# Will this change to a Trainium2 kernel pass its check?

The kernel runs 3 model parts in a row (tinystar, lstm, stablelm) on the 8 cores of one Trainium2 chip. It is written with Tile and Bass and kept as a source tree under src/, which a build step joins into one file. The check builds it, runs it in the instruction-level simulator with the race detector on, and compares the outputs with a reference. The source before the change passes.

## The change

~~~diff
--- a/src/common/consts.py
+++ b/src/common/consts.py
@@ -2,7 +2,7 @@
 from src.common.order import Section
 from src.common.types import BF16, F32, P, Act, Alu
 class Consts:
-    def __init__(self, lanes, arena):
+    def __init__(self, lanes, arena, first):
         nc = lanes.nc
         region = arena.region("const")
         self.ident = region.take("ident", [P, P], BF16)
@@ -16,6 +16,7 @@
         self.spark = region.take("spark", [P, 1], F32)
         self.loaded = lanes.dma("consts")
         with Section(lanes, "consts") as s:
+            first(s, self)
             n = s.pool.mark(nc.gpsimd.iota(count[:], [[1, 8]], base=0, channel_multiplier=0, allow_small_or_imprecise_dtypes=True))
             s.sp.wait(s.pool, n)
             s.load(self.loaded, self.core[:], count[:, bass.ds(self.pid, 1)], self.core, count)
--- a/src/duet.py
+++ b/src/duet.py
@@ -2,6 +2,7 @@
 from src.common.order import Section
 from src.common.types import Act
 from src.lstm import cell, project, start, steps
+from src.lstm.config import EARLY
 from src.stablelm import attend, heads, load, output
 class Duet:
     def __init__(self, lanes, arena, c, ls, sl, keys, stream, exchange):
@@ -40,14 +41,14 @@
     def pieces(self):
         low, high = (0, 1), (2, 3)
         return (
-            (self.pump(2), self.second_drive, self.own_inputs(0), self.by_step(2), self.by_step(3), self.drive(1, low), self.turn(4)),
-            (self.pump(2), self.own_inputs(1), self.drive(1, high), self.turn(5)),
-            (self.pump(2), self.project(0), self.first_rows, self.by_step(4), self.by_step(5), self.drive(2, low), self.turn(3)),
-            (self.pump(2), self.own_inputs(2), self.drive(2, high), self.statistics, self.turn(5)),
-            (self.pump(2), self.by_step(6), self.by_step(7), self.drive(3, low), self.turned, self.turn(3)),
-            (self.pump(2), self.own_inputs(3), self.drive(3, high), self.qkv(0), self.turn(5)),
-            (self.pump(2), self.project(1), self.qkv(1), self.turn(4)),
-            (self.pump(2), self.project(2), self.qkv(2), self.rotate),
+            (self.pump(3), self.second_drive, self.own_inputs(0), self.by_step(2), self.by_step(3), self.drive(1, low), self.turn(4)),
+            (self.pump(3), self.own_inputs(1), self.drive(1, high), self.turn(5)),
+            (self.pump(3), self.project(0), self.first_rows, self.by_step(4), self.by_step(5), self.drive(2, low), self.turn(4)),
+            (self.pump(3), self.own_inputs(2), self.drive(2, high), self.statistics, self.turn(5)),
+            (self.pump(3), self.by_step(6), self.by_step(7), self.drive(3, low), self.turned, self.turn(4)),
+            (self.pump(3), self.own_inputs(3), self.drive(3, high), self.qkv(0), self.turn(5)),
+            (self.pump(3), self.project(1), self.qkv(1), self.turn(5)),
+            (self.pump(3), self.project(2), self.qkv(2), self.rotate),
         )
     def sends(self):
         ls, sl, gather = self.ls, self.sl, self.exchange.gather
@@ -56,13 +57,14 @@
         tokens = lambda: self.outputs.tokens(self.exchange, ls)
         return ((inputs(4),), (inputs(5),), (lambda: gather(sl.x[:], ls.first[:]), inputs(6)), (inputs(7),), (rows(0),), (), (rows(1),),
                 (rows(2), tokens))
-    def run(self, x, outputs):
+    def run(self, outputs):
         self.outputs = outputs
         lanes, arena, c, ls, sl = self.lanes, self.arena, self.c, self.ls, self.sl
-        start.turned(lanes, arena, c, ls, x, self.exchange)
+        for n in range(EARLY):
+            start.send_inputs(ls, self.exchange, n, hold=n == 1)
         start.start_state(lanes, arena, c, ls)
         for n, (pieces, sends) in enumerate(zip(self.pieces(), self.sends())):
-            steps.run(lanes, arena, c, ls, n, self.exchange, self.turn(3), pieces, sends)
+            steps.run(lanes, arena, c, ls, n, self.exchange, lambda s: None, pieces, sends)
             if n == 3:
                 norm.power(lanes, c, sl, self.exchange.cc.last_trigger)
         with Section(lanes, "queries") as s:
--- a/src/lstm/start.py
+++ b/src/lstm/start.py
@@ -2,26 +2,19 @@
 from src.common.order import Section
 from src.common.types import P
 from src.lstm import cell
-from src.lstm.config import EARLY, FIRST_I, FT, KT, PER, SEQS
-def turned(lanes, arena, c, p, x, exchange):
-    half = FT // 2 * P
-    with Section(lanes, "handover") as s:
-        ready = [moves.copy(s, s.act, p.y0[:, 0:half], x[0][:]), moves.copy(s, s.dve, p.y0[:, half:], x[1][:])]
-        s.done(s.act, x[0])
-        s.done(s.dve, x[1])
-        for h, lane in enumerate((s.act, s.dve)):
-            s.pe.wait(lane, ready[h])
-            n = moves.turn(s, c, arena.bank16(6 + h), [p.y0[:, (3 * h + f) * P:(3 * h + f + 1) * P] for f in range(FT // 2)])
-            lane.wait(s.pe, n)
-        for h, lane in enumerate((s.act, s.dve)):
-            src = arena.bank16(6 + h)[:, 0:half].rearrange("p (f i) -> p f i", i=P)[:, :, FIRST_I:].rearrange("p f (s b) -> p f s b", b=PER)
-            moves.copy(s, lane, p.xsend[:].rearrange("p s f b -> p f s b")[:, 3 * h:3 * h + 3], src)
-            s.done(lane, p.xsend)
-        s.done(s.act, p.y0, arena.pairs[3])
-        s.done(s.dve, p.y0, arena.pairs[3])
-        s.done(s.pe, p.y0, c.ident, arena.pairs[3])
-    for n in range(EARLY):
-        send_inputs(p, exchange, n, hold=n == 1)
+from src.lstm.config import FIRST_I, KT, PER, SEQS
+def turned(s, arena, c, p, ready):
+    out = p.xsend[:].rearrange("p s f b -> p f s b")
+    for h, (lane, first, n) in enumerate(((s.act, 0, 4), (s.dve, 4, 2))):
+        s.pe.wait(s.dve, ready[h])
+        ps = arena.bank16(6 + h)[:, 0:n * P]
+        k = moves.turn(s, c, ps, [p.y0[:, f * P:(f + 1) * P] for f in range(first, first + n)])
+        src = ps.rearrange("p (f i) -> p f i", i=P)[:, :, FIRST_I:].rearrange("p f (s b) -> p f s b", b=PER)
+        moves.copy_after(s, lane, out[:, first:first + n], src, (s.pe, k))
+        s.hand(lane, p.xsend)
+        s.done(lane, arena.pairs[3])
+    s.done(s.dve, p.y0)
+    s.done(s.pe, p.y0, c.ident, arena.pairs[3])
 def send_inputs(p, exchange, n, hold=False):
     exchange.gather(p.xt[n][:], p.xsend[:, n].rearrange("p f b -> p (f b)"), hold=hold)
 def start_state(lanes, arena, c, p):
--- a/src/schedule.py
+++ b/src/schedule.py
@@ -6,6 +6,7 @@
 from src.duet import Duet
 from src.outputs import Outputs
 from src.lstm import load as lstm_load
+from src.lstm import start as lstm_start
 from src.lstm.config import STEPS
 from src.lstm.plan import Plan as LstmPlan
 from src.stablelm import load as stablelm_load
@@ -25,15 +26,14 @@
     for load in values[12:14]:
         load.over(sl.w[2])
     w_back, w_in, h0a, h0b, c0, *rest = lstm_load.loads(ins, c, ls)
-    start = [c0.over(slots[6]), *rest, w_v.over(slots[6]), h0a.over(slots[0]), w_q.over(slots[0]), h0b.over(slots[1]), w_k.over(slots[1])]
-    wkv, w_q1, w_o1 = second[:3]
-    return [*first, wkv, *keys[0], w_q1, w_o1, *keys[1], *second[3:9], w_back, w_in, *keys[2], *keys[3], *second[9:], *keys[4], *start,
-            *(half for pair in keys[5:] for half in pair), *values, w_o]
+    start = [c0.over(slots[6]), h0a.over(slots[0]), h0b.over(slots[1]), *rest, *keys[2], w_v.over(slots[6]), w_q.over(slots[0]), w_k.over(slots[1])]
+    return [*first, *second[:4], *keys[0], *second[4:9], *keys[1], w_back, w_in, *second[9:], *start,
+            *(half for pair in keys[3:] for half in pair), *values, w_o]
 def run(tc, ins, outs):
     nc = tc.nc
     arena, lanes = Arena(nc), Lanes(tc)
     ts, ls, sl = TinystarPlan(arena), LstmPlan(arena), StablelmPlan(arena)
-    c = Consts(lanes, arena)
+    c = Consts(lanes, arena, lambda s, c: tinystar_load.first(s, ins, c, ts, lanes.dma("tokens")))
     outputs = Outputs(nc, outs, c.pid)
     stream = Stream(lanes)
     stream.add(all_loads(ins, c, ts, ls, sl))
@@ -47,8 +47,9 @@
         def before_last():
             with Section(lanes, "sl_columns") as s:
                 stablelm_load.columns(s, arena, c, sl, 4)
-        tinystar.run(lanes, arena, c, ts, stream, exchange, ins, between, before_last)
-        Duet(lanes, arena, c, ls, sl, keys, stream, exchange).run(ts.x, outputs)
+        hand_over = lambda s, ready: lstm_start.turned(s, arena, c, ls, ready)
+        tinystar.run(lanes, arena, c, ts, stream, exchange, ins, between, before_last, ls.y0, hand_over)
+        Duet(lanes, arena, c, ls, sl, keys, stream, exchange).run(outputs)
     for half in range(2):
         outputs.store_last(sl.y2all[half], half)
 
--- a/src/tinystar/config.py
+++ b/src/tinystar/config.py
@@ -5,7 +5,7 @@
 SCALE = 0.125
 NEG = -1e30
 JT = 8
-HALF = D // 2
+PARTS = (slice(0, 512), slice(512, D))
 GROUPS, PER = 3, 4
 ROWS = 32
 G_A, B_A, G_M, B_M, B_UP, B_Q, B_KV = 0, 6, 12, 18, 24, 48, 60
--- a/src/tinystar/ffn.py
+++ b/src/tinystar/ffn.py
@@ -2,23 +2,25 @@
 from src.common.order import Section
 from src.common.types import P, Act, Alu
 from src.common.warm import warm
-from src.tinystar.config import B_M, B_UP, D, EPS, G_M, HALF, KT
+from src.tinystar.config import B_M, B_UP, D, EPS, G_M, KT, PARTS
 from src.tinystar.project import normed
 UP_BANKS = (4, 5, 0, 1, 4, 5)
-def residual(s, arena, c, p, l, lhs, weights, row, ready):
-    nc, n = s.lanes.nc, 6 * len(weights)
-    for h in range(2):
-        cols, out = slice(h * HALF, (h + 1) * HALF), arena.bank(2 + h)[:, 0:HALF]
+def residual(s, arena, c, p, l, lhs, weights, row, ready, y=None):
+    nc, n, counts = s.lanes.nc, 6 * len(weights), []
+    for h, part in enumerate(PARTS):
+        out = arena.bank(2 + h)[:, 0:part.stop - part.start]
         for k in range(n):
             ready(k)
             s.arrived(s.pe, weights[k // 6])
-            nc.tensor.matmul(out, lhsT=lhs[:, k, :], rhs=weights[k // 6][:, k % 6, cols], start=k == 0, stop=False)
-        bias = p.rows[l][:, row + cols.start:row + cols.stop]
+            nc.tensor.matmul(out, lhsT=lhs[:, k, :], rhs=weights[k // 6][:, k % 6, part], start=k == 0, stop=False)
+        bias = p.rows[l][:, row + part.start:row + part.stop]
         m = s.pe.mark(nc.tensor.matmul(out, lhsT=c.ones[:, 0:P], rhs=bias, start=False, stop=True))
         s.dve.wait(s.pe, m)
-        s.dve.mark(nc.vector.tensor_tensor(p.x[h][:], p.x[h][:], out, Alu.add))
-        s.dve.wait_self()
-        s.dve.mark(nc.vector.bn_stats(p.st[:, h, :], p.x[h][:]))
+        counts.append(s.dve.mark(nc.vector.tensor_tensor(p.x[h][:] if y is None else y[:, part], p.x[h][:], out, Alu.add)))
+        if y is None:
+            s.dve.wait_self()
+            s.dve.mark(nc.vector.bn_stats(p.st[:, h, :], p.x[h][:]))
+    return counts
 def up(s, arena, p, l, weights, tiles):
     nc, groups = s.lanes.nc, []
     for g, bank in enumerate(UP_BANKS):
@@ -42,7 +44,7 @@
                                                 bias=p.vec[l][:, B_UP + t:B_UP + t + 1]))
         groups.append(n)
     return groups
-def run(lanes, arena, c, p, l, stream, loads):
+def run(lanes, arena, c, p, l, stream, loads, y=None, tail=None):
     pairs = arena.pairs
     with Section(lanes, f"out{l}") as s:
         w_o = p.slots.take()
@@ -63,10 +65,14 @@
         s.done(s.act, p.ht, p.hid, p.vec[l], pairs[0], pairs[2], pairs[3])
         stream.pump(s, loads[1])
         downs = [p.slots.take() for _ in range(4)]
-        residual(s, arena, c, p, l, p.hid, downs, D, lambda k: s.pe.wait(s.act, groups[k // 4]))
-        warm(s, arena, 0, c.ident[:], downs[3][:, 0, 0:512], 0 if l else 7)
+        counts = residual(s, arena, c, p, l, p.hid, downs, D, lambda k: s.pe.wait(s.act, groups[k // 4]), y)
+        if tail:
+            tail(s, counts)
+        else:
+            warm(s, arena, 0, c.ident[:], downs[3][:, 0, 0:512], 7)
+            norm.finish_stats(s, p, EPS)
         p.slots.free(s, *downs)
+        stream.pump(s, loads[2])
         s.done(s.pe, p.hid, p.rows[l], pairs[1], c.ident, c.ones)
-        norm.finish_stats(s, p, EPS)
         s.done(s.dve, p.ht, p.vec[l], pairs[1], pairs[3], *p.x)
 
--- a/src/tinystar/layers.py
+++ b/src/tinystar/layers.py
@@ -1,18 +1,21 @@
 from src.tinystar import attend, ffn, project, start
 from src.tinystar.config import E, LAYERS
-def run(lanes, arena, c, p, stream, exchange, ins, between, before_last):
+def run(lanes, arena, c, p, stream, exchange, ins, between, before_last, y, tail):
     gap, vectors = start.run(lanes, arena, c, p, stream, ins)
     for l in range(LAYERS):
         project.run(lanes, arena, c, p, l)
         exchange.gather(p.kvall[l][:], p.kv[:])
         if l == 0:
             start.later(lanes, arena, c, p, ins, gap, vectors)
-        attend.run(lanes, arena, c, p, l, stream, (7, 12)[l])
+        attend.run(lanes, arena, c, p, l, stream, (7, 7)[l])
         if l == 0:
             start.second_vectors(lanes, arena, c, p)
             lanes.nc.gpsimd.memset(p.qt[E:E + 1, :, :], 0.0)
             between()
         else:
             before_last()
-        ffn.run(lanes, arena, c, p, l, stream, ((1, 8), (1, 12))[l])
+        if l == 0:
+            ffn.run(lanes, arena, c, p, l, stream, (1, 7, 2))
+        else:
+            ffn.run(lanes, arena, c, p, l, stream, (1, 12, 0), y, tail)
 
--- a/src/tinystar/load.py
+++ b/src/tinystar/load.py
@@ -8,20 +8,26 @@
 def key_value_weights(ins, p, l):
     view = lambda name: ins[name][l, :, :].rearrange("(p k) n -> p k n", k=KT)
     return Load(p.wkv[l], (p.wkv[l][:, :, 0:E], view("tinystar_w_k")), (p.wkv[l][:, :, E:P], view("tinystar_w_v")))
-def vectors(s, ins, p, l, lane):
-    load = lambda out, in_: s.load(lane, out, in_, engine=None if l else s.lanes.nc.scalar)
-    for at, name in ((G_A, "g_a"), (B_A, "b_a"), (G_M, "g_m"), (B_M, "b_m")):
+def first_vectors(s, ins, p, l, lane, engine=None):
+    load = lambda out, in_: s.load(lane, out, in_, engine=engine)
+    for at, name in ((G_A, "g_a"), (B_A, "b_a")):
         load(p.vec16[l][:, at:at + KT], ins["tinystar_" + name][l, :].rearrange("(p k) -> p k", k=KT))
-    load(p.vec16[l][:, B_UP:B_Q].rearrange("p (b k) -> p b k", k=KT), ins["tinystar_b_up"][l, :].rearrange("(b p k) -> p b k", p=P, k=KT))
     heads = ins["tinystar_b_q"][l, :].rearrange("(h e) -> h e", e=E)
     for h, name in enumerate(("b_k", "b_v")):
         cols = slice(h * E, (h + 1) * E)
         load(p.vrows[l][0:HEADS, cols], heads)
         load(p.vrows[l][HEADS:HEADS + 1, cols], ins["tinystar_" + name][l:l + 1, :])
+    s.done(lane, p.vrows[l], p.vec16[l])
+def other_vectors(s, ins, p, l, lane):
+    load = lambda out, in_: s.load(lane, out, in_)
+    for at, name in ((G_M, "g_m"), (B_M, "b_m")):
+        load(p.other16[l][:, at - G_M:at - G_M + KT], ins["tinystar_" + name][l, :].rearrange("(p k) -> p k", k=KT))
+    up = ins["tinystar_b_up"][l, :].rearrange("(b p k) -> p b k", p=P, k=KT)
+    load(p.other16[l][:, B_UP - G_M:].rearrange("p (b k) -> p b k", k=KT), up)
     for h, name in enumerate(("b_o", "b_down")):
         load(p.rows[l][0:1, h * D:(h + 1) * D], ins["tinystar_" + name][l:l + 1, :])
-    s.done(lane, p.vrows[l], p.rows[l], p.vec16[l])
-def vector_columns(s, arena, c, p, l, bank, lane):
+    s.done(lane, p.rows[l], p.other16[l])
+def first_columns(s, arena, c, p, l, bank, lane):
     nc = s.lanes.nc
     n = HEADS + 1
     ps = arena.bank16(bank)[:, 0:n]
@@ -29,11 +35,14 @@
     k = s.pe.mark(nc.tensor.transpose(ps, p.vrows[l][:], c.ident[0:n, 0:n]))
     s.done(s.pe, p.vrows[l])
     s.dve.wait(lane, lane.n)
-    s.dve.mark(nc.vector.tensor_copy(p.vec[l][:, 0:B_Q], p.vec16[l][:]))
+    s.dve.mark(nc.vector.tensor_copy(p.vec[l][:, 0:G_M], p.vec16[l][:]))
     s.dve.wait(s.pe, k)
     s.dve.mark(nc.vector.tensor_scalar(p.vec[l][:, B_Q:B_KV], ps[:, 0:HEADS], SCALE, None, Alu.mult))
     s.dve.mark(nc.vector.tensor_copy(p.vec[l][:, B_KV:B_KV + 1], ps[:, HEADS:n]))
     s.done(s.dve, p.vec[l], p.vec16[l])
+def other_columns(s, p, l):
+    s.dve.mark(s.lanes.nc.vector.tensor_copy(p.vec[l][:, G_M:B_Q], p.other16[l][:]))
+    s.done(s.dve, p.vec[l], p.other16[l])
 def blocks(ins, p, l):
     view = lambda name: ins[name][l, :, :].rearrange("(p k) n -> p k n", k=KT)
     up = view("tinystar_w_up")
--- a/src/tinystar/plan.py
+++ b/src/tinystar/plan.py
@@ -1,10 +1,10 @@
 from src.common.stream import Slots
 from src.common.types import BF16, F32, P
-from src.tinystar.config import B_Q, D, E, FFN, GROUPS, JT, KT, LAYERS, VECTORS
+from src.tinystar.config import B_Q, D, E, FFN, G_M, GROUPS, JT, KT, LAYERS, PARTS, VECTORS
 class Plan:
     def __init__(self, arena):
         act = arena.region("act")
-        self.x = [act.take(f"ts_x{h}", [P, D // 2], F32) for h in range(2)]
+        self.x = [act.take(f"ts_x{h}", [P, part.stop - part.start], F32) for h, part in enumerate(PARTS)]
         self.kvall = [act.take("ts_kvall0", [P, 8, P], BF16)]
         self.wkv = [act.take("ts_wkv0", [P, KT, P], BF16)]
         act = arena.region("act", skip=12 * 1024)
@@ -33,7 +33,8 @@
         self.maskt = late.take("ts_maskt", [P, 2, P], BF16)
         self.rows = [const.take(f"ts_rows{l}", [1, 2 * D], BF16) for l in range(LAYERS)]
         self.vrows = [const.take(f"ts_vrows{l}", [VECTORS - B_Q, P], BF16) for l in range(LAYERS)]
-        self.vec16 = [const.take(f"ts_vec16{l}", [P, B_Q], BF16) for l in range(LAYERS)]
+        self.vec16 = [const.take(f"ts_vec16{l}", [P, G_M], BF16) for l in range(LAYERS)]
+        self.other16 = [const.take(f"ts_other16{l}", [P, B_Q - G_M], BF16) for l in range(LAYERS)]
         self.vec = [const.take(f"ts_vec{l}", [P, VECTORS], F32) for l in range(LAYERS)]
         ring = arena.region("ring")
         self.slots = Slots([ring.take(f"ts_w{i}", [P, 6, D], BF16) for i in range(7)])
--- a/src/tinystar/project.py
+++ b/src/tinystar/project.py
@@ -1,11 +1,10 @@
 from src.common import norm
 from src.common.order import Section
 from src.common.types import P, Act, Alu
-from src.tinystar.config import B_A, B_KV, B_Q, D, E, G_A, HALF, HEADS, KT, PER, ROWS, SCALE
+from src.tinystar.config import B_A, B_KV, B_Q, E, G_A, HEADS, KT, PARTS, PER, ROWS, SCALE
 def normed(s, arena, c, p, l, gain, bias):
     vec = p.vec[l]
-    ready = norm.centre(s, p.xn[:, 0:HALF], p.x[0][:], p)
-    ready = norm.centre(s, p.xn[:, HALF:D], p.x[1][:], p)
+    ready = max(norm.centre(s, p.xn[:, part], x[:], p) for part, x in zip(PARTS, p.x))
     tiles = []
     for h, lane in enumerate((s.dve, s.act)):
         ps = arena.bank16(6 + h)
--- a/src/tinystar/start.py
+++ b/src/tinystar/start.py
@@ -2,15 +2,17 @@
 from src.common.order import Section
 from src.common.types import F32, P, Alu
 from src.tinystar import load
-from src.tinystar.config import E, EPS, HALF, LAYERS, NEG, ROWS
+from src.tinystar.config import E, EPS, LAYERS, NEG, PARTS, ROWS
 def gaps(nc, gap):
     for g in range(P // ROWS):
         nc.gpsimd.iota(gap[ROWS * g:ROWS * (g + 1), :], [[-128, 2], [-1, 8], [-8, 16]], base=0, channel_multiplier=8,
                        allow_small_or_imprecise_dtypes=True)
-def rows_beyond(nc, p):
-    nc.gpsimd.memset(p.qt[E:P, :, :], 0.0)
-    nc.gpsimd.memset(p.kt[E:P, :, :], 1.0)
-    nc.gpsimd.memset(p.vt[:, :, E:], 1.0)
+def rows_beyond(s, p):
+    nc = s.lanes.nc
+    s.dve.mark(nc.vector.memset(p.qt[E:P, :, :], 0.0))
+    s.dve.mark(nc.vector.memset(p.kt[E:P, :, :], 1.0))
+    s.dve.mark(nc.vector.memset(p.vt[:, :, E:], 1.0))
+    s.done(s.dve, p.qt, p.kt, p.vt)
 def masks(s, arena, c, p, gap):
     nc = s.lanes.nc
     s.dve.mark(nc.vector.tensor_scalar(gap[:], gap[:], c.core[:, 0:1], 0.0, Alu.add, Alu.is_ge))
@@ -27,30 +29,32 @@
     nc = lanes.nc
     gap = arena.region("act", skip=36 * 1024).take("gap", [P, 2 * P], F32)
     gaps(nc, gap)
-    rows_beyond(nc, p)
-    tokens, vectors = lanes.dma("tokens"), [lanes.dma(f"vectors{l}") for l in range(LAYERS)]
+    vectors = [lanes.dma(f"vectors{l}") for l in range(LAYERS)]
     with Section(lanes, "start") as s:
-        load.first(s, ins, c, p, tokens)
         stream.pump(s, 2)
-        load.vectors(s, ins, p, 0, vectors[0])
-        s.dve.wait(tokens, tokens.n)
-        for h in range(2):
-            moves.copy(s, s.dve, p.x[h][:], p.xn[:, h * HALF:(h + 1) * HALF])
-        s.dve.wait_self()
-        norm.stats(s, [x[:] for x in p.x], p, EPS)
-        s.done(s.dve, p.xn, *p.x)
-        load.vector_columns(s, arena, c, p, 0, 4, vectors[0])
+        load.first_vectors(s, ins, p, 0, vectors[0], nc.scalar)
+        rows_beyond(s, p)
+        norm.stats(s, [p.xn[:, part] for part in PARTS], p, EPS)
+        for part, x in zip(PARTS, p.x):
+            moves.copy(s, s.act, x[:], p.xn[:, part])
+        s.done(s.act, p.xn, *p.x)
+        s.done(s.dve, p.xn)
+        load.first_columns(s, arena, c, p, 0, 4, vectors[0])
         s.done(s.pe, arena.pairs[2], c.ident)
         s.done(s.dve, arena.pairs[2])
     return gap, vectors
 def later(lanes, arena, c, p, ins, gap, vectors):
     with Section(lanes, "masks") as s:
         masks(s, arena, c, p, gap)
-        load.vectors(s, ins, p, 1, vectors[1])
+        load.other_vectors(s, ins, p, 0, vectors[0])
+        load.first_vectors(s, ins, p, 1, vectors[1])
+        load.other_vectors(s, ins, p, 1, vectors[1])
         s.done(s.pe, p.mask, c.ident)
 def second_vectors(lanes, arena, c, p):
     with Section(lanes, "vectors") as s:
-        load.vector_columns(s, arena, c, p, 1, 5, Arrived())
+        load.other_columns(s, p, 0)
+        load.other_columns(s, p, 1)
+        load.first_columns(s, arena, c, p, 1, 5, Arrived())
         s.done(s.pe, arena.pairs[2], c.ident)
         s.done(s.dve, arena.pairs[2])
 class Arrived:
~~~

## Review

The diff replaces s.done by s.hand on p.xsend in src/lstm/start.py, moves tinystar_load.first into the consts Section, and reorders waits. The first question is what Section, done, hand, arrived and load in src/common/order.py, imported by the hunks, do with semaphores and with Tile's order.

~~~text
$ cat -n src/common/order.py | sed -n '1,80p'
1	class Lane:
2	    def __init__(self, engine, sem):
3	        self.engine, self.sem, self.n, self.seen = engine, sem, 0, {}
4	    def mark(self, inst, by=1):
5	        inst.then_inc(self.sem, by)
6	        self.n += by
7	        return self.n
8	    def wait(self, other, n):
9	        if n > self.seen.get(other, 0):
10	            self.engine.wait_ge(other.sem, n)
11	            self.seen[other] = n
12	    def wait_self(self):
13	        self.wait(self, self.n)
14	class Lanes:
15	    def __init__(self, tc):
16	        nc = tc.nc
17	        self.tc, self.nc = tc, nc
18	        self.pe = Lane(nc.tensor, tc.alloc_semaphore("lane_pe"))
19	        self.act = Lane(nc.scalar, tc.alloc_semaphore("lane_act"))
20	        self.dve = Lane(nc.vector, tc.alloc_semaphore("lane_dve"))
21	        self.pool = Lane(nc.gpsimd, tc.alloc_semaphore("lane_pool"))
22	        self.sp = Lane(nc.sync, None)
23	        self.dmas = []
24	    def dma(self, name):
25	        lane = Lane(None, self.tc.alloc_semaphore(name))
26	        self.dmas.append(lane)
27	        return lane
28	class Section:
29	    def __init__(self, lanes, name):
30	        self.lanes, self.name, self.keys, self.credits, self.arrivals = lanes, name, {}, {}, {}
31	        self.ends, self.hands = {}, []
32	        self.pe, self.act, self.dve, self.pool, self.sp = lanes.pe, lanes.act, lanes.dve, lanes.pool, lanes.sp
33	    def _all(self):
34	        return [self.pe, self.act, self.dve, self.pool, self.sp, *self.lanes.dmas]
35	    def __enter__(self):
36	        for lane in self._all():
37	            lane.n, lane.seen = 0, {}
38	        self.guard = self.lanes.tc.tile_critical(name=self.name, done=self.keys)
39	        self.guard.__enter__()
40	        return self
41	    def done(self, lane, *tensors):
42	        self.ends.setdefault(lane, {}).update((t.name, t) for t in tensors)
43	    def hand(self, lane, *tensors, skip=0):
44	        self.hands.append((lane, lane.n + skip, tensors))
45	    def give(self, what, lane, n=None):
46	        self.credits.setdefault(what, []).append((lane, lane.n if n is None else n))
47	    def claim(self, lane, *what):
48	        for one in what:
49	            for other, n in self.credits.pop(one, ()):
50	                lane.wait(other, n)
51	    def arrived(self, lane, tensor):
52	        for dma, n in self.arrivals.get(tensor.name, ()):
53	            lane.wait(dma, n)
54	    def load(self, lane, out, in_, *tensors, engine=None, run=None):
55	        cap = {"max_dma_last_dim": run} if run else {}
56	        n = lane.mark((engine or self.lanes.nc.sync).dma_start(out=out, in_=in_, **cap), 16)
57	        if tensors:
58	            self.done(lane, *tensors)
59	        return n
60	    def __exit__(self, *args):
61	        if args[0] is None:
62	            for lane, n, tensors in self.hands:
63	                self.keys.setdefault((lane.sem, min(n, lane.n)), []).extend(t[:] for t in tensors)
64	            for lane in self._all():
65	                if lane.n:
66	                    self.keys.setdefault((lane.sem, lane.n), []).extend(t[:] for t in self.ends.get(lane, {}).values())
67	        return self.guard.__exit__(*args)
~~~

order.py answers it: a Section resets lane counts (36-37), hands tensors out at the lane's last count (64-66), and hand fixes an earlier count (43-44, 62-63). The diff also reorders all_loads and pump counts. How does src/common/stream.py, imported by src/tinystar/plan.py, issue loads, block on slots and record arrivals?

~~~text
$ cat -n src/common/stream.py | sed -n '1,80p'
1	RING = 10
2	class Load:
3	    def __init__(self, tensor, *copies, run=None):
4	        self.tensor, self.copies, self.names, self.run = tensor, copies, [tensor.name], run
5	    def over(self, *tensors):
6	        self.names += [t.name for t in tensors]
7	        return self
8	class Slots:
9	    def __init__(self, tensors):
10	        self.tensors, self.put, self.got = tensors, 0, 0
11	    def free(self, s, *tensors):
12	        s.hand(s.pe, *tensors)
13	        for t in tensors:
14	            s.give(t.name, s.pe)
15	    def load(self, view):
16	        self.put += 1
17	        t = self.tensors[(self.put - 1) % len(self.tensors)]
18	        return Load(t, (t[:], view), run=1536)
19	    def halves(self, low, high):
20	        load = self.load(low)
21	        half = load.tensor.shape[0] // 2
22	        return Load(load.tensor, (load.tensor[0:half], low), (load.tensor[half:], high), run=1536)
23	    def take(self):
24	        self.got += 1
25	        return self.tensors[(self.got - 1) % len(self.tensors)]
26	class Stream:
27	    def __init__(self, lanes):
28	        self.lanes = lanes
29	        self.rings = [lanes.dma(f"ring{i}") for i in range(RING)]
30	        self.loads, self.sent = [], 0
31	    def add(self, loads):
32	        self.loads += loads
33	    def pump(self, s, n=1):
34	        for load in self.loads[self.sent:self.sent + n]:
35	            lane = self.rings[self.sent % RING]
36	            s.sp.wait(lane, lane.n)
37	            s.claim(s.sp, *load.names)
38	            for out, in_ in load.copies:
39	                s.load(lane, out, in_, run=load.run)
40	            s.hand(lane, load.tensor)
41	            s.arrivals.setdefault(load.tensor.name, []).append((lane, lane.n))
42	            self.sent += 1
~~~

stream.py shows pump sends loads in list order, with SP waiting for the ring's earlier loads of the Section (36) and for credits given in the same Section (37, and 47-50 of order.py), and take counts upwards and returns the next slot without a wait (23-25). The diff of src/schedule.py moves h0a and h0b ahead of w_v, and keys[2] later, to just before w_v, w_q, w_k. What is the complete load list, and which slots does each load lie over?

~~~text
$ cat -n src/schedule.py | sed -n '1,60p'
1	from src.common.arena import Arena
2	from src.common.consts import Consts
3	from src.common.exchange import Exchange
4	from src.common.order import Lanes, Section
5	from src.common.stream import Stream
6	from src.duet import Duet
7	from src.outputs import Outputs
8	from src.lstm import load as lstm_load
9	from src.lstm.config import STEPS
10	from src.lstm.plan import Plan as LstmPlan
11	from src.stablelm import load as stablelm_load
12	from src.stablelm.keys import Keys
13	from src.stablelm.plan import Plan as StablelmPlan
14	from src.tinystar import layers as tinystar
15	from src.tinystar import load as tinystar_load
16	from src.tinystar.plan import Plan as TinystarPlan
17	SENDS = 2 + STEPS + STEPS + 1 + 1 + STEPS // 2 + 2 + 2
18	def all_loads(ins, c, ts, ls, sl):
19	    first, second = tinystar_load.loads(ins, ts, 0), tinystar_load.loads(ins, ts, 1)
20	    halves = stablelm_load.cache(sl.raw, ins["stablelm_k_past"], 2)
21	    keys = [halves[i:i + 2] for i in range(0, len(halves), 2)]
22	    values = stablelm_load.cache(sl.values, ins["stablelm_v_past"], 2)
23	    w_q, w_k, w_v, w_o = stablelm_load.weights(ins, sl)
24	    slots = ts.slots.tensors
25	    for load in values[12:14]:
26	        load.over(sl.w[2])
27	    w_back, w_in, h0a, h0b, c0, *rest = lstm_load.loads(ins, c, ls)
28	    start = [c0.over(slots[6]), *rest, w_v.over(slots[6]), h0a.over(slots[0]), w_q.over(slots[0]), h0b.over(slots[1]), w_k.over(slots[1])]
29	    wkv, w_q1, w_o1 = second[:3]
30	    return [*first, wkv, *keys[0], w_q1, w_o1, *keys[1], *second[3:9], w_back, w_in, *keys[2], *keys[3], *second[9:], *keys[4], *start,
31	            *(half for pair in keys[5:] for half in pair), *values, w_o]
32	def run(tc, ins, outs):
33	    nc = tc.nc
34	    arena, lanes = Arena(nc), Lanes(tc)
35	    ts, ls, sl = TinystarPlan(arena), LstmPlan(arena), StablelmPlan(arena)
36	    c = Consts(lanes, arena)
37	    outputs = Outputs(nc, outs, c.pid)
38	    stream = Stream(lanes)
39	    stream.add(all_loads(ins, c, ts, ls, sl))
40	    keys = Keys(sl)
41	    buffers = [*(t[:] for t in (*ts.kvall, *ls.xt, *ls.state, sl.x, *sl.mixall, *sl.y2all)), *outputs.buffers()]
42	    vectors = lanes.dma("sl_vectors")
43	    with Exchange(tc, SENDS, buffers) as exchange:
44	        def between():
45	            with Section(lanes, "sl_small") as s:
46	                stablelm_load.small(s, ins, sl, vectors)
47	        def before_last():
48	            with Section(lanes, "sl_columns") as s:
49	                stablelm_load.columns(s, arena, c, sl, 4)
50	        tinystar.run(lanes, arena, c, ts, stream, exchange, ins, between, before_last)
51	        Duet(lanes, arena, c, ls, sl, keys, stream, exchange).run(ts.x, outputs)
52	    for half in range(2):
53	        outputs.store_last(sl.y2all[half], half)
~~~

schedule.py shows the old list with keys interleaved and w_v, w_q, w_k over slots[6], slots[0], slots[1] (20-31). Hazards opened: load order against memory reuse, raw key buffers against turns, y0 written in the last down projection, semaphores across Sections. Where does StablelmPlan place raw, w and weights, and what lies there with them?

~~~text
$ cat -n src/stablelm/plan.py | sed -n '1,60p'
1	from src.common.types import BF16, F32, P
2	from src.stablelm.config import BATCH, CHUNK, GROUPS, HALF, HEADS, KT, OWN, PER, ROT, RUN
3	KB = 1024
4	VALUES = (("ring", 18 * KB), ("ring", 27 * KB), ("ring", 36 * KB), ("ring", 45 * KB), ("raw", 0), ("ring", 0), ("ring", 54 * KB), ("raw", 8 * KB))
5	class Plan:
6	    def __init__(self, arena):
7	        const = arena.region("const", skip=14 * KB + 512)
8	        self.rows = const.take("sl_rows", [2 * KT, P], BF16)
9	        self.vec = const.take("sl_vec", [P, 2 * KT], F32)
10	        self.bias = const.take("sl_bias", [1, 3 * OWN], BF16)
11	        self.cs16 = const.take("sl_cs16", [P, 4, ROT], BF16)
12	        self.cs = const.take("sl_cs", [P, 4, ROT], F32)
13	        self.stack = const.take("sl_stack", [P, OWN // HEADS], BF16)
14	        self.place = const.take("sl_place", [P, PER], F32)
15	        self.quarter = const.take("sl_quarter", [P, GROUPS], F32)
16	        self.w = [arena.region("ring", skip=skip * KB).take(f"sl_w{n}", [P, KT, OWN], BF16) for n, skip in (("q", 0), ("k", 9), ("v", 54))]
17	        self.w_o = arena.region("ring", skip=9 * KB).take("sl_w_o", [P, KT, OWN], BF16)
18	        keys = arena.region("keys")
19	        self.keys = [keys.take(f"sl_k{i}", [P, CHUNK, P, 2], BF16) for i in range(BATCH // CHUNK)]
20	        keys = arena.region("keys", skip=P)
21	        self.raw = [keys.take(f"sl_raw{i}", [P, CHUNK, RUN], BF16) for i in range(BATCH // CHUNK)]
22	        self.values = [arena.region(name, skip=skip).take(f"sl_v{i}", [P, CHUNK, RUN], BF16) for i, (name, skip) in enumerate(VALUES)]
23	        early = arena.region("act")
24	        self.x = early.take("sl_x", [P, 8, P], BF16)
25	        self.xown = early.take("sl_xown", [P, OWN], BF16)
26	        self.st = early.take("sl_st", [P, 2, 6], F32)
27	        self.mv = early.take("sl_mv", [P, 2], F32)
28	        self.rstd = early.take("sl_rstd", [P, 1], F32)
29	        self.stat = early.take("sl_stat", [P, 8, GROUPS], F32)
30	        early = arena.region("act", skip=3 * KB)
31	        self.qkv = early.take("sl_qkv", [P, 3 * OWN], F32)
32	        self.rot = early.take("sl_rot", [P, 2, 8 * 2 * ROT], F32)
33	        self.qd = early.take("sl_qd", [P, OWN], BF16)
34	        self.qx = early.take("sl_qx", [P, 2, HEADS, BATCH], BF16)
35	        self.y2all = [arena.region("act", skip=8 * KB).take(f"sl_y2all{i}", [P, 8, OWN], BF16) for i in range(2)]
36	        self.xn = arena.region("act", skip=43904).take("sl_xn", [P, HALF], BF16)
37	        late = arena.region("act", skip=12 * KB)
38	        self.scores = late.take("sl_scores", [P, GROUPS, P], F32)
39	        self.back = late.take("sl_back", [P, GROUPS, P], BF16)
40	        self.weights = late.take("sl_weights", [P, GROUPS, P], BF16)
41	        self.px = [late.take(f"sl_px{g}", [P, 2, 8, PER], BF16) for g in range(GROUPS - 1)]
42	        self.px.append(arena.region("act", skip=43904).take("sl_px3", [P, 2, 8, PER], BF16))
43	        self.ht = arena.region("act", skip=26112).take("sl_ht", [P, KT, P], BF16)
44	        late = arena.region("act", skip=26112)
45	        self.m1 = late.take("sl_m1", [P, HEADS, P], BF16)
46	        self.mix32 = late.take("sl_mix32", [P, OWN], F32)
47	        self.mixb = late.take("sl_mixb", [P, OWN], BF16)
48	        self.mixt = [late.take(f"sl_mixt{i}", [P, 2, P // 2], BF16) for i in range(2)]
49	        self.y2 = late.take("sl_y2", [P, OWN], BF16)
50	        self.conv = late.take("sl_conv", [P, 2, P], F32)
51	        self.mixall = [late.take(f"sl_mixall{i}", [P, 8, 2, P // 2], BF16) for i in range(2)]
~~~

stablelm/plan.py puts w_q, w_k, w_v at ring 0, 9, 54 KB, raw at keys plus P, and its constants at 14 KB plus 512 (7, 16-21). Splitting vec16 may move const. Where does LstmPlan, imported in schedule.py, place y0, xsend, the initial states and weights, and what overlaps them?

~~~text
$ cat -n src/lstm/plan.py | sed -n '1,60p'
1	from src.common.types import BF16, F32, P
2	from src.lstm.config import FT, HID, KT, PER, SEQS, STEPS
3	class Plan:
4	    def __init__(self, arena):
5	        early = arena.region("act", skip=3072)
6	        self.xt = [early.take(f"ls_xt{n}", [P, 8, FT * PER], BF16) for n in range(STEPS)]
7	        act = arena.region("act", skip=12 * 1024)
8	        self.state = [act.take(f"ls_state{i}", [P, 2, KT, SEQS], BF16) for i in range(4)]
9	        self.h0t = act.take("ls_h0t", [P, KT, SEQS], BF16)
10	        self.xs = [act.take(f"ls_xs{i}", [P, 2, FT, SEQS], BF16) for i in range(4)]
11	        self.xown = act.take("ls_xown", [P, STEPS, SEQS], BF16)
12	        self.send = [act.take(f"ls_send{i}", [P, SEQS], BF16) for i in range(2)]
13	        self.cell = [act.take(f"ls_cell{i}", [P, SEQS], F32) for i in range(2)]
14	        self.gate = act.take("ls_gate", [P, 4, SEQS], F32)
15	        self.prod = act.take("ls_prod", [P, 2, SEQS], F32)
16	        self.xsend = act.take("ls_xsend", [P, STEPS, FT, PER], BF16)
17	        self.yt = act.take("ls_yt", [P, 2, SEQS], BF16)
18	        self.y1 = [act.take(f"ls_y1{i}", [SEQS, 2, P], BF16) for i in range(4)]
19	        self.y0 = arena.region("act", skip=46080).take("y0", [P, FT * P], BF16)
20	        const = arena.region("const", skip=11 * 1024)
21	        self.w_own = const.take("ls_w_own", [P, KT, P], BF16)
22	        self.b_in = const.take("ls_b_in", [1, 4 * P], BF16)
23	        self.b_own = const.take("ls_b_own", [P, 1], F32)
24	        raw = arena.region("raw")
25	        self.w_in = raw.take("ls_w_in", [P, KT, 4 * P], BF16)
26	        self.w_back = raw.take("ls_w_back", [P, KT, 4 * P], BF16)
27	        self.h0 = [arena.region("ring", skip=(8 + 9 * i) * 1024).take(f"ls_h0{i}", [SEQS, HID // 2], BF16) for i in range(2)]
28	        late = arena.region("ring", skip=62 * 1024)
29	        self.c0 = late.take("ls_c0", [SEQS, P], BF16)
30	        self.b_row = late.take("ls_b_row", [1, P], BF16)
31	        self.first = late.take("ls_first", [P, P], BF16)
~~~

lstm/plan.py puts y0 at act 46080, xsend in act after 12 KB, h0 in ring at 8 and 17 KB, c0 at 62 KB, w_own in const at 11 KB (5-31). The diff now writes y0 and xsend while tinystar tiles live. Which tinystar tiles in src/tinystar/plan.py lie at those act bytes, and what fills const below 11 KB?

~~~text
$ cat -n src/tinystar/plan.py | sed -n '1,60p'
1	from src.common.stream import Slots
2	from src.common.types import BF16, F32, P
3	from src.tinystar.config import B_Q, D, E, FFN, GROUPS, JT, KT, LAYERS, VECTORS
4	class Plan:
5	    def __init__(self, arena):
6	        act = arena.region("act")
7	        self.x = [act.take(f"ts_x{h}", [P, D // 2], F32) for h in range(2)]
8	        self.kvall = [act.take("ts_kvall0", [P, 8, P], BF16)]
9	        self.wkv = [act.take("ts_wkv0", [P, KT, P], BF16)]
10	        act = arena.region("act", skip=12 * 1024)
11	        self.kvall.append(act.take("ts_kvall1", [P, 8, P], BF16))
12	        self.wkv.append(act.take("ts_wkv1", [P, KT, P], BF16))
13	        self.xn = act.take("ts_xn", [P, D], BF16)
14	        self.ht = act.take("ts_ht", [P, KT, P], BF16)
15	        self.qt = act.take("ts_qt", [P, GROUPS, 512], BF16)
16	        self.kt = act.take("ts_kt", [P, JT, P], BF16)
17	        self.kv = act.take("ts_kv", [P, P], BF16)
18	        self.vrow = act.take("ts_vrow", [P, JT, P], BF16)
19	        self.vt = act.take("ts_vt", [P, JT, E + 2], BF16)
20	        self.st = act.take("ts_st", [P, 2, 6], F32)
21	        self.mv = act.take("ts_mv", [P, 2], F32)
22	        self.rstd = act.take("ts_rstd", [P, 1], F32)
23	        self.top = act.take("ts_top", [P, 12], BF16)
24	        self.pt = [act.take(f"ts_pt{i}", [P, 512], BF16) for i in range(4)]
25	        self.inv = act.take("ts_inv", [P, 4], F32)
26	        self.quotient = act.take("ts_quotient", [P, 4, E], BF16)
27	        self.mix = act.take("ts_mix", [P, KT, P], BF16)
28	        self.hid = act.take("ts_hid", [P, FFN // P, P], BF16)
29	        const = arena.region("const", skip=2048)
30	        self.mask = const.take("ts_mask", [P, 2 * P], BF16)
31	        late = arena.region("act", skip=43904)
32	        assert act.at <= late.at
33	        self.maskt = late.take("ts_maskt", [P, 2, P], BF16)
34	        self.rows = [const.take(f"ts_rows{l}", [1, 2 * D], BF16) for l in range(LAYERS)]
35	        self.vrows = [const.take(f"ts_vrows{l}", [VECTORS - B_Q, P], BF16) for l in range(LAYERS)]
36	        self.vec16 = [const.take(f"ts_vec16{l}", [P, B_Q], BF16) for l in range(LAYERS)]
37	        self.vec = [const.take(f"ts_vec{l}", [P, VECTORS], F32) for l in range(LAYERS)]
38	        ring = arena.region("ring")
39	        self.slots = Slots([ring.take(f"ts_w{i}", [P, 6, D], BF16) for i in range(7)])
~~~

tinystar/plan.py shows no tinystar tile named above maskt at act 43904 (31-33), so y0 stays clear, likely. Pumping more per piece may now send values early, and values[12:14] lie over sl.w[2] at ring 54 KB. Which lines of src pump, build Loads and give credits, and how many loads precede those values?

~~~text
$ grep -rnE 'pump\(|Load\(|slots\.(load|halves)\(|\.give\(|CHUNK =|^BATCH|CHUNK, |range\(BATCH|^[A-Z, ]*OWN.* = ' src
src/duet.py:13:    def pump(self, n):
src/duet.py:14:        return lambda s: self.stream.pump(s, n)
src/duet.py:21:        return lambda s: s.give(("inputs", n // 2), s.dve, cell.by_step(s, s.dve, self.ls, n // 2, n % 2))
src/duet.py:43:            (self.pump(2), self.second_drive, self.own_inputs(0), self.by_step(2), self.by_step(3), self.drive(1, low), self.turn(4)),
src/duet.py:44:            (self.pump(2), self.own_inputs(1), self.drive(1, high), self.turn(5)),
src/duet.py:45:            (self.pump(2), self.project(0), self.first_rows, self.by_step(4), self.by_step(5), self.drive(2, low), self.turn(3)),
src/duet.py:46:            (self.pump(2), self.own_inputs(2), self.drive(2, high), self.statistics, self.turn(5)),
src/duet.py:47:            (self.pump(2), self.by_step(6), self.by_step(7), self.drive(3, low), self.turned, self.turn(3)),
src/duet.py:48:            (self.pump(2), self.own_inputs(3), self.drive(3, high), self.qkv(0), self.turn(5)),
src/duet.py:49:            (self.pump(2), self.project(1), self.qkv(1), self.turn(4)),
src/duet.py:50:            (self.pump(2), self.project(2), self.qkv(2), self.rotate),
src/duet.py:71:            self.stream.pump(s, len(self.stream.loads) - self.stream.sent)
src/tinystar/start.py:34:        stream.pump(s, 2)
src/tinystar/project.py:47:            s.give(2 + n, lane)
src/tinystar/ffn.py:52:        stream.pump(s, loads[0])
src/tinystar/ffn.py:64:        stream.pump(s, loads[1])
src/tinystar/attend.py:133:        stream.pump(s, loads)
src/tinystar/load.py:10:    return Load(p.wkv[l], (p.wkv[l][:, :, 0:E], view("tinystar_w_k")), (p.wkv[l][:, :, E:P], view("tinystar_w_v")))
src/tinystar/load.py:42:    loads = [p.slots.load(view("tinystar_w_q")), p.slots.halves(w_o[0], w_o[1])]
src/tinystar/load.py:43:    return loads + [p.slots.load(up[:, :, b * D:(b + 1) * D]) for b in range(4)] + [p.slots.load(down[b]) for b in range(4)]
src/common/stream.py:14:            s.give(t.name, s.pe)
src/common/stream.py:18:        return Load(t, (t[:], view), run=1536)
src/common/stream.py:22:        return Load(load.tensor, (load.tensor[0:half], low), (load.tensor[half:], high), run=1536)
src/common/stream.py:33:    def pump(self, s, n=1):
src/lstm/project.py:21:    s.give(bank, s.act, moves.copy_after(s, s.act, p.y1[i][:].rearrange("p t u -> p (t u)"), ps, (s.pe, n)))
src/lstm/project.py:30:    s.give(bank, s.dve, moves.copy_after(s, s.dve, p.first[:], ps, (s.pe, n)))
src/lstm/cell.py:46:    s.give(("gates", i % 2), s.act, tan)
src/lstm/load.py:7:    return Load(w, *((w[:, :, q * P:(q + 1) * P], view[:, g, bass.ds(pid, 1), :, :].rearrange("p c k u -> p (c k) u")) for q, g in enumerate(GATES)))
src/lstm/load.py:12:    b_in = Load(p.b_in, *((p.b_in[:, q * P:(q + 1) * P], bias[:, g, bass.ds(c.pid, 1), :].rearrange("o c u -> o (c u)")) for q, g in enumerate(GATES)))
src/lstm/load.py:16:    h0 = [Load(t, (t[:], ins["lstm_h0"][:, i * HID // 2:(i + 1) * HID // 2])) for i, t in enumerate(p.h0)]
src/lstm/load.py:17:    return [gate_columns(c.pid, p.w_back, ins["lstm_w_back"]), gate_columns(c.pid, p.w_in, ins["lstm_w_in"]), *h0, Load(p.c0, (p.c0[:], c0)),
src/lstm/load.py:18:            Load(p.b_row, (p.b_row[:], b_row)), b_in, Load(p.w_own, (p.w_own[:], w_own))]
src/stablelm/config.py:1:BATCH, D, HEADS, E, PAST = 128, 2048, 4, 64, 128
src/stablelm/config.py:4:OWN = HEADS * E
src/stablelm/config.py:7:CHUNK = 16
src/stablelm/plan.py:2:from src.stablelm.config import BATCH, CHUNK, GROUPS, HALF, HEADS, KT, OWN, PER, ROT, RUN
src/stablelm/plan.py:19:        self.keys = [keys.take(f"sl_k{i}", [P, CHUNK, P, 2], BF16) for i in range(BATCH // CHUNK)]
src/stablelm/plan.py:21:        self.raw = [keys.take(f"sl_raw{i}", [P, CHUNK, RUN], BF16) for i in range(BATCH // CHUNK)]
src/stablelm/plan.py:22:        self.values = [arena.region(name, skip=skip).take(f"sl_v{i}", [P, CHUNK, RUN], BF16) for i, (name, skip) in enumerate(VALUES)]
src/stablelm/attend.py:3:from src.stablelm.config import CHUNK, E, HEADS, OWN, PER, SCALE
(52 lines in all)
~~~

The printed Load lines give 11 tinystar loads per layer if wkv leads, eight lstm loads, eight key pairs; the list is cut at 40. New pumps before Duet sum 2+7+1+7+2+7+1+12=39. Does the last piece's pump reach values[12:14] before qkv(2), and where is sl.w[2] credited or released in src/duet.py?

~~~text
$ cat -n src/duet.py | sed -n '6,80p'
6	class Duet:
7	    def __init__(self, lanes, arena, c, ls, sl, keys, stream, exchange):
8	        self.lanes, self.arena, self.c, self.ls, self.sl, self.stream, self.exchange = lanes, arena, c, ls, sl, stream, exchange
9	        self.keys = keys
10	        self.own = [lanes.dma(f"own{i}") for i in range(5)]
11	    def turn(self, n):
12	        return lambda s: self.keys.turn(s, n)
13	    def pump(self, n):
14	        return lambda s: self.stream.pump(s, n)
15	    def drive(self, i, quarters, step=(0, 1)):
16	        return lambda s: cell.drive(s, self.arena, self.c, self.ls, i, quarters, step)
17	    def second_drive(self, s):
18	        s.pe.wait(s.dve, s.dve.n)
19	        self.drive(0, range(4), (1,))(s)
20	    def by_step(self, n):
21	        return lambda s: s.give(("inputs", n // 2), s.dve, cell.by_step(s, s.dve, self.ls, n // 2, n % 2))
22	    def own_inputs(self, i):
23	        def piece(s):
24	            s.sp.wait(s.dve, s.dve.n)
25	            project.own_columns(s, self.c, self.ls, i, self.own[i])
26	        return piece
27	    def project(self, i):
28	        return lambda s: project.pair(s, self.arena, self.c, self.ls, i, 7)
29	    def first_rows(self, s):
30	        project.first_rows(s, self.arena, self.c, self.ls, 6)
31	    def statistics(self, s):
32	        heads.statistics(s, self.sl)
33	        load.own_input(s, self.c, self.sl, self.own[4])
34	    def turned(self, s):
35	        heads.turned(s, self.arena, self.c, self.sl)
36	    def qkv(self, part):
37	        return lambda s: heads.project(s, self.arena, self.c, self.sl, part)
38	    def rotate(self, s):
39	        heads.rotate(s, self.sl)
40	    def pieces(self):
41	        low, high = (0, 1), (2, 3)
42	        return (
43	            (self.pump(2), self.second_drive, self.own_inputs(0), self.by_step(2), self.by_step(3), self.drive(1, low), self.turn(4)),
44	            (self.pump(2), self.own_inputs(1), self.drive(1, high), self.turn(5)),
45	            (self.pump(2), self.project(0), self.first_rows, self.by_step(4), self.by_step(5), self.drive(2, low), self.turn(3)),
46	            (self.pump(2), self.own_inputs(2), self.drive(2, high), self.statistics, self.turn(5)),
47	            (self.pump(2), self.by_step(6), self.by_step(7), self.drive(3, low), self.turned, self.turn(3)),
48	            (self.pump(2), self.own_inputs(3), self.drive(3, high), self.qkv(0), self.turn(5)),
49	            (self.pump(2), self.project(1), self.qkv(1), self.turn(4)),
50	            (self.pump(2), self.project(2), self.qkv(2), self.rotate),
51	        )
52	    def sends(self):
53	        ls, sl, gather = self.ls, self.sl, self.exchange.gather
54	        inputs = lambda n: lambda: start.send_inputs(ls, self.exchange, n)
55	        rows = lambda i: lambda: self.outputs.rows(self.exchange, ls, i)
56	        tokens = lambda: self.outputs.tokens(self.exchange, ls)
57	        return ((inputs(4),), (inputs(5),), (lambda: gather(sl.x[:], ls.first[:]), inputs(6)), (inputs(7),), (rows(0),), (), (rows(1),),
58	                (rows(2), tokens))
59	    def run(self, x, outputs):
60	        self.outputs = outputs
61	        lanes, arena, c, ls, sl = self.lanes, self.arena, self.c, self.ls, self.sl
62	        start.turned(lanes, arena, c, ls, x, self.exchange)
63	        start.start_state(lanes, arena, c, ls)
64	        for n, (pieces, sends) in enumerate(zip(self.pieces(), self.sends())):
65	            steps.run(lanes, arena, c, ls, n, self.exchange, self.turn(3), pieces, sends)
66	            if n == 3:
67	                norm.power(lanes, c, sl, self.exchange.cc.last_trigger)
68	        with Section(lanes, "queries") as s:
69	            s.act.mark(lanes.nc.scalar.activation(c.spark[:], c.minus_half[:], Act.Exp))
70	            s.done(s.act, c.spark, c.minus_half)
71	            self.stream.pump(s, len(self.stream.loads) - self.stream.sent)
72	            heads.spread(s, self.arena, self.c, self.sl)
73	        self.decode()
74	        outputs.rows(self.exchange, ls, 3)
75	        outputs.store_tokens()
76	        for i in range(4):
77	            outputs.store_rows(i)
78	        for half in range(2):
79	            self.exchange.gather(sl.mixall[half][:].rearrange("p r u b -> p r (u b)"), sl.mixt[half][:].rearrange("p u b -> p (u b)"))
80	        for half in range(2):
~~~

The hunk of src/duet.py with the pieces puts self.pump(3) ahead of qkv(0), qkv(1) and qkv(2), and the file imports heads from src/stablelm. Values tiles 5 and 6 lie at ring 0 and 54 KB with w_q and w_v. Which of sl.w does each qkv call read, on which engine, and what releases or credits it?

~~~text
$ cat -n src/stablelm/heads.py | sed -n '1,60p'
1	from src.common import moves, norm
2	from src.common.types import P, Alu, Axis
3	from src.stablelm.config import BATCH, E, EPS, GROUPS, HEADS, KT, OWN, PER, ROT
4	def halves(p):
5	    x = p.x[:].rearrange("b r n -> b (r n)")
6	    return [x[:, h * 512:(h + 1) * 512] for h in range(2)]
7	def statistics(s, p):
8	    norm.stats(s, halves(p), p, EPS)
9	    s.done(s.dve, p.x)
10	def turned(s, arena, c, p):
11	    ready = [norm.centre(s, p.xn[:, h * 512:(h + 1) * 512], x, p) for h, x in enumerate(halves(p))]
12	    s.done(s.dve, p.mv, p.rstd, p.xn, p.x)
13	    for h, lane in enumerate((s.dve, s.act)):
14	        ps = arena.bank16(6 + h)
15	        n = norm.turn(s, c, 6 + h, ps, [p.xn[:, k * P:(k + 1) * P] for k in range(4 * h, 4 * h + 4)], ready[h])
16	        lane.wait(s.pe, n)
17	        for k in (*range(4 * h, 4 * h + 4), *range(8 + 4 * h, 12 + 4 * h)):
18	            i = k % 4
19	            norm.scale(s, lane, p.ht[:, k, :], ps[:, i * P:(i + 1) * P], p.vec[:, k:k + 1], p.vec[:, KT + k:KT + k + 1])
20	        s.give(6 + h, lane)
21	        s.done(lane, p.ht, p.vec, arena.pairs[3])
22	    s.done(s.pe, p.xn, c.ident, arena.pairs[3])
23	def project(s, arena, c, p, n):
24	    nc = s.lanes.nc
25	    bank, cols = 6 + n % 2, slice(n * OWN, (n + 1) * OWN)
26	    s.claim(s.pe, bank)
27	    ps = arena.bank(bank)[:, 0:OWN]
28	    for k in range(KT):
29	        nc.tensor.matmul(ps, lhsT=p.ht[:, k, :], rhs=p.w[n][:, k, :], start=k == 0, stop=False)
30	    k = s.pe.mark(nc.tensor.matmul(ps, lhsT=c.ones[:, 0:P], rhs=p.bias[:, cols], start=False, stop=True))
31	    s.give(p.w[n].name, s.pe, k)
32	    lane = s.dve if n % 2 else s.act
33	    s.give(bank, lane, moves.copy_after(s, lane, p.qkv[:, cols], ps, (s.pe, k)))
34	    s.done(s.pe, p.ht, p.w[n], p.bias, c.ones, arena.pairs[3])
35	    s.done(lane, p.qkv, arena.pairs[3])
36	def rotate(s, p):
37	    nc = s.lanes.nc
38	    x = p.qkv[:, 0:2 * OWN].rearrange("p (h t r) -> p h t r", h=2 * HEADS, r=ROT)[:, :, 0:2, :]
39	    a, b = (p.rot[:, i, :].rearrange("p (h t r) -> p h t r", t=2, r=ROT) for i in range(2))
40	    s.dve.mark(nc.vector.tensor_tensor(a, x, p.cs[:, 0:2, :].unsqueeze(1).to_broadcast([P, 2 * HEADS, 2, ROT]), Alu.mult))
41	    for t in range(2):
42	        one = p.cs[:, 2 + t:3 + t, :].to_broadcast([P, 2 * HEADS, ROT])
43	        s.dve.mark(nc.vector.tensor_tensor(b[:, :, t, :], x[:, :, 1 - t, :], one, Alu.mult))
44	    s.dve.wait_self()
45	    n = s.dve.mark(nc.vector.tensor_tensor(x, a, b, Alu.add))
46	    s.dve.wait_self()
47	    q, k = p.qkv[:, 0:OWN], p.qkv[:, OWN:2 * OWN]
48	    s.dve.mark(nc.vector.tensor_tensor(k, q, k, Alu.mult))
49	    s.dve.wait_self()
50	    s.dve.mark(nc.vector.tensor_reduce(p.stat[:, 7, :], k.rearrange("p (h e) -> p h e", e=E), axis=Axis.X, op=Alu.add))
51	    moves.copy_after(s, s.act, p.qd[:], q, (s.dve, n))
52	    s.done(s.dve, p.qkv, p.rot, p.cs, p.stat)
53	    s.done(s.act, p.qkv, p.qd)
54	def regroup(s, p, ps, values, out, picks, rows=slice(0, P)):
55	    nc, n = s.lanes.nc, rows.stop - rows.start
56	    spread = p.conv[:, picks, 0:n].rearrange("p (c j) -> p c j", j=PER)
57	    cols = n // PER
58	    first = rows.start // PER
59	    wide = values[:, first:first + cols].unsqueeze(2).to_broadcast([P, cols, PER])
60	    k = s.dve.mark(nc.vector.tensor_tensor(spread, wide, p.place[:].unsqueeze(1).to_broadcast([P, cols, PER]), Alu.mult))
~~~

The lines show heads.project(2) reading w[2] on PE and giving w_v's credit only after its matmuls (29-31), and piece 7 calling pump before qkv(2) (duet.py 50). Piece tuples run through steps.run (64-65). Does src/lstm/steps.py keep one Section and the tuple's order, and could anything make SP wait before that pump?

~~~text
$ cat -n src/lstm/steps.py | sed -n '1,60p'
1	from src.common.order import Section
2	from src.lstm import cell
3	def run(lanes, arena, c, p, n, exchange, wait, pieces, after):
4	    i, t = divmod(n, 2)
5	    with Section(lanes, f"step{n}") as s:
6	        if n == 0:
7	            state = p.h0t
8	            first, ready = cell.back(s, arena, p, 0, 0, state)
9	            wait(s)
10	            ready, _ = (cell.by_step(s, s.dve, p, 0, k) for k in range(2))
11	            s.pe.wait(s.dve, ready)
12	            cell.drive(s, arena, c, p, 0, range(4), (0,))
13	            first = ready = s.pe.n
14	            s.done(s.pe, state)
15	        else:
16	            state = p.state[(n - 1) // 2]
17	            first, ready = cell.back(s, arena, p, i, t, state[:, (n - 1) % 2])
18	            s.hand(s.pe, state)
19	        cell.advance(s, arena, p, i, t, ready)
20	        s.sp.wait(s.pe, first)
21	        for piece in pieces:
22	            piece(s)
23	    exchange.gather(p.state[i][:, t], p.send[t][:])
24	    for piece in after:
25	        piece()
~~~

steps.py keeps one Section and tuple order (5, 21-22); before the pump, its own code makes SP wait only for first from cell.back (17, 20). By the list, pump 8 covers 60-62 if loads gives wkv plus ten and cache two per tile. Do the definitions confirm those counts, and does load.first release xn?

~~~text
$ grep -rnE 'def (cache|loads|first)\(|key_value_weights|return .*Load\(|for .* in .*(tensors|tiles|parts|pieces|halves)|done\(.*p\.xn|blocks\(|out.*p\.xn\[|load\(.*p\.xn' src
src/duet.py:64:        for n, (pieces, sends) in enumerate(zip(self.pieces(), self.sends())):
src/tinystar/start.py:41:        s.done(s.dve, p.xn, *p.x)
src/tinystar/project.py:57:        s.done(s.dve, p.mv, p.xn, *p.x)
src/tinystar/project.py:59:        s.done(s.pe, p.xn, c.ident)
src/tinystar/ffn.py:59:        s.done(s.dve, p.mv, p.xn)
src/tinystar/ffn.py:62:        s.done(s.pe, p.ht, p.xn, pairs[0], pairs[2], pairs[3])
src/tinystar/attend.py:59:        s.pe.wait(s.dve, max(self.topped[g, m] for m in tiles))
src/tinystar/attend.py:60:        for m in tiles:
src/tinystar/attend.py:64:        self.based.update({(g, m): n for m in tiles})
src/tinystar/load.py:5:def first(s, ins, c, p, lane):
src/tinystar/load.py:7:    return s.load(lane, p.xn[:], view.rearrange("i c d -> i (c d)"), p.xn)
src/tinystar/load.py:8:def key_value_weights(ins, p, l):
src/tinystar/load.py:10:    return Load(p.wkv[l], (p.wkv[l][:, :, 0:E], view("tinystar_w_k")), (p.wkv[l][:, :, E:P], view("tinystar_w_v")))
src/tinystar/load.py:37:def blocks(ins, p, l):
src/tinystar/load.py:44:def loads(ins, p, l):
src/tinystar/load.py:45:    return [key_value_weights(ins, p, l), *blocks(ins, p, l)]
src/schedule.py:21:    keys = [halves[i:i + 2] for i in range(0, len(halves), 2)]
src/common/moves.py:4:    for t in tiles:
src/common/stream.py:6:        self.names += [t.name for t in tensors]
src/common/stream.py:13:        for t in tensors:
src/common/stream.py:18:        return Load(t, (t[:], view), run=1536)
src/common/stream.py:22:        return Load(load.tensor, (load.tensor[0:half], low), (load.tensor[half:], high), run=1536)
src/common/order.py:42:        self.ends.setdefault(lane, {}).update((t.name, t) for t in tensors)
src/common/order.py:63:                self.keys.setdefault((lane.sem, min(n, lane.n)), []).extend(t[:] for t in tensors)
src/lstm/steps.py:21:        for piece in pieces:
src/lstm/load.py:7:    return Load(w, *((w[:, :, q * P:(q + 1) * P], view[:, g, bass.ds(pid, 1), :, :].rearrange("p c k u -> p (c k) u")) for q, g in enumerate(GATES)))
src/lstm/load.py:10:def loads(ins, c, p):
src/lstm/load.py:17:    return [gate_columns(c.pid, p.w_back, ins["lstm_w_back"]), gate_columns(c.pid, p.w_in, ins["lstm_w_in"]), *h0, Load(p.c0, (p.c0[:], c0)),
src/stablelm/load.py:32:def cache(tensors, src, parts=1):
src/stablelm/load.py:35:    return [Load(t, (t[:, k * n:(k + 1) * n, :], view(CHUNK * i + k * n)), run=512) for i, t in enumerate(tensors) for k in range(parts)]
src/stablelm/load.py:38:    return [Load(t, (t[:], view(name))) for t, name in zip((*p.w, p.w_o), "qkvo")]
src/stablelm/heads.py:11:    ready = [norm.centre(s, p.xn[:, h * 512:(h + 1) * 512], x, p) for h, x in enumerate(halves(p))]
src/stablelm/heads.py:12:    s.done(s.dve, p.mv, p.rstd, p.xn, p.x)
src/stablelm/heads.py:22:    s.done(s.pe, p.xn, c.ident, arena.pairs[3])
~~~

Confirmed: 11 loads per tinystar layer (load.py 42-45), two per cache tile (35); first releases xn (7). Terms 22+8+16+3=49 place values[12:14] at 61-62, within pump 8's 60-62. How do docs describe unordered accesses inside a tile_critical block?

~~~text
$ grep -rnE 'tile_critical|race detect|overlap.*(tile|tensor|critical)|manual.*sem' docs
(library or docs, not printed)
~~~

02-tile.md line 118: between the instructions of a tile_critical section's body, Tile adds no waits. Which result does the check give for the unordered w_v overwrite in step7?

## Verdict

1. The change reorders all_loads, pumps 39 loads before Duet (2+7+1+7+2+7+1+12) and three per piece.
2. Counts, not in list order: 22 tinystar loads, 8 lstm, 16 keys, 3 weights, so values start at index 49 (load.py 43-45, stablelm/load.py 35). Piece 8 pumps 60-62; values[12:14] are 61-62.
3. Those copies fill sl_v6 at ring 54 KB, where w_v lies (stablelm/plan.py 4, 16, 22). Piece 8 pumps before qkv(2), which reads w_v on PE and gives its credit afterwards (heads.py 29-31). claim therefore finds no credit (order.py 47-50), and over(sl.w[2]) guards nothing. Ahead of that pump, the body's own code makes SP wait for PE only at cell.back's first (steps.py 17-20). Before: 43+16=59 loads were sent, so these copies fell into the later queries Section, ordered at its edge.
4. Tile adds no waits between the body's instructions: DMA writes and PE reads of w_v are unordered. This weighs most and should fire.
5. Closed: xn is released by its load (tinystar/load.py 7). y0 at 46080 is clear of maskt, 43904 plus 512. tinystar const ends near 9.9 KB, below 11 KB, likely. Turns remain 32: the old wait ran only in step 0 (steps.py 6-9), 3+29 against 32.
6. Open: bn_aggr over 512 and 256 columns, xsend's exact bytes, bank reuse in the last tail. Each weighs less than step 4.

Forecast: data race.

## The check

~~~text
tile_stack_tinystar_lstm_stablelm.py: 35 modules, 1527 lines
E   concourse.bass_interp.WorkerRaceCondition: Worker process crashed during simulation: 1 (exit code 1), 2 (exit code 1), 3 (exit code 1), 4 (exit code 1), 6 (exit code 1), 7 (exit code 1), 8 (exit code 1)
E   Worker 1 raised bass_rust.RaceCondition: Single-core race (core 0)
E   READ(timed_kernel/sl_wv_189) without proper synchronization with prior op WRITE(timed_kernel/sl_v6_213) that updates ring1 to 128, but this READ only waited on ring1 >= 112. The prior op is SDMA packets on HWDGE queue of SP (qSPDynamicHW) engines 0,1,2,3,4,5,6,7,8,9,10,11,12,13,14,15 (#106 on engine 0).
E   Prior Instruction I-2847 :  SP DMACopy wait:S[ring1]>=112 out=[dt.bfloat16@timed_kernel/sl_v6_213_set:[[4096, 128], [256, 8], [1, 256]]] in=[dt.bfloat16@stablelm_v_past_set+3145728:[[256, 128], [32768, 8], [1, 256]]] queue=qSPDynamicHW mode=Copy oob_is_err=True cce_op=AluOpType.bypass single_packet=False ant_dge_precooked=True  update:S[ring1]+=16 layer=timed_kernel
E   Current Instruction I-2864 :  PE Matmult out=[dt.float32@banks67_set:[[1024, 128], [1, 256]]] in=[dt.bfloat16@timed_kernel/sl_wv_189_set:[[4096, 128], [1, 256]], dt.bfloat16@timed_kernel/sl_ht_235_set:[[2048, 128], [1, 128]]] start_tensor_calc=True stop_tensor_calc=False tile_size=(128, 128) tile_position=(0, 0)  layer=timed_kernel
E   Prior WRITE AP: PhysicalAccessPattern(ap=[[4096, 128], [256, 8], [1, 256]], offset=0, dtype=dt.bfloat16, dynamic_ap_info=None, memref='timed_kernel/sl_v6_213', memsetref='timed_kernel/sl_v6_213_set', shape_register=None, bass_ap=None)
E   Current READ AP: PhysicalAccessPattern(ap=[[4096, 128], [1, 256]], offset=0, dtype=dt.bfloat16, dynamic_ap_info=None, memref='timed_kernel/sl_wv_189', memsetref='timed_kernel/sl_wv_189_set', shape_register=None, bass_ap=None)
E   Shadow view of prior WRITE:1560
E   Shadow view of current READ:1574
E   Prior Instruction Traceback:
E     File "test_sim_stack_tinystar_lstm_stablelm.py", line 1161, in test_tile_stack_tinystar_lstm_stablelm
E       _rtest()
E     File "test_sim_stack_tinystar_lstm_stablelm.py", line 867, in test_tile_stack_tinystar_lstm_stablelm
E       _ret = tile_stack_tinystar_lstm_stablelm_kernel(tc, ins, outs)
E     File "src/main.py:9, in tile_stack_tinystar_lstm_stablelm_kernel
E       schedule__run(tc, ins, outs)
E     File "src/schedule.py:52, in schedule__run
E       duet__Duet(lanes, arena, c, ls, sl, keys, stream, exchange).run(outputs)
E     File "src/duet.py:67, in run
E       lstm_steps__run(lanes, arena, c, ls, n, self.exchange, lambda s: None, pieces, sends)
E     File "src/lstm/steps.py:22, in lstm_steps__run
E       piece(s)
E     File "src/duet.py:15, in <lambda>
E       return lambda s: self.stream.pump(s, n)
E     File "src/common/stream.py:39, in pump
E       s.load(lane, out, in_, run=load.run)
E     File "src/common/order.py:56, in load
E       n = lane.mark((engine or self.lanes.nc.sync).dma_start(out=out, in_=in_, **cap), 16)
E   Current Instruction Traceback:
E     File "test_sim_stack_tinystar_lstm_stablelm.py", line 1161, in test_tile_stack_tinystar_lstm_stablelm
E       _rtest()
E     File "test_sim_stack_tinystar_lstm_stablelm.py", line 867, in test_tile_stack_tinystar_lstm_stablelm
E       _ret = tile_stack_tinystar_lstm_stablelm_kernel(tc, ins, outs)
E     File "src/main.py:9, in tile_stack_tinystar_lstm_stablelm_kernel
E       schedule__run(tc, ins, outs)
E     File "src/schedule.py:52, in schedule__run
E       duet__Duet(lanes, arena, c, ls, sl, keys, stream, exchange).run(outputs)
E     File "src/duet.py:67, in run
E       lstm_steps__run(lanes, arena, c, ls, n, self.exchange, lambda s: None, pieces, sends)
E     File "src/lstm/steps.py:22, in lstm_steps__run
...
E     File "src/stablelm/heads.py:29, in stablelm_heads__project
E       nc.tensor.matmul(ps, lhsT=p.ht[:, k, :], rhs=p.w[n][:, k, :], start=k == 0, stop=False)
E   caused by RuntimeError: in instruction I-2864: OpDebugInfo(OpDebugInfoData { op_name: None, tensorizer_id: None, filename: Some("tile_stack_tinystar_lstm_stablelm.py"), lineno: Some(463), bass_funcname: Some("stablelm_heads__project"), kernel_name: Some("test_tile_stack_tinystar_lstm_stablelm:timed_kernel"), 
E   (The other workers' errors are in this exception's `raised`, and on stderr.)
1 failed
~~~

## Finding the cause

The check answers data race: PE's read of sl_wv at heads.py 29 is unordered with the DMA write of sl_v6 from the pump in a step, ring1 from 112 to 128. Which lines of src read or credit the weights p.w, and which pump lines of the changed duet.py stand before them?

~~~text
$ grep -rnE '(p|sl)\.w\[|(p|sl)\.values|self\.qkv\(|\.pump\(|\.w_in\b' src
src/duet.py:15:        return lambda s: self.stream.pump(s, n)
src/duet.py:44:            (self.pump(3), self.second_drive, self.own_inputs(0), self.by_step(2), self.by_step(3), self.drive(1, low), self.turn(4)),
src/duet.py:45:            (self.pump(3), self.own_inputs(1), self.drive(1, high), self.turn(5)),
src/duet.py:46:            (self.pump(3), self.project(0), self.first_rows, self.by_step(4), self.by_step(5), self.drive(2, low), self.turn(4)),
src/duet.py:47:            (self.pump(3), self.own_inputs(2), self.drive(2, high), self.statistics, self.turn(5)),
src/duet.py:48:            (self.pump(3), self.by_step(6), self.by_step(7), self.drive(3, low), self.turned, self.turn(4)),
src/duet.py:49:            (self.pump(3), self.own_inputs(3), self.drive(3, high), self.qkv(0), self.turn(5)),
src/duet.py:50:            (self.pump(3), self.project(1), self.qkv(1), self.turn(5)),
src/duet.py:51:            (self.pump(3), self.project(2), self.qkv(2), self.rotate),
src/duet.py:73:            self.stream.pump(s, len(self.stream.loads) - self.stream.sent)
src/tinystar/start.py:34:        stream.pump(s, 2)
src/tinystar/ffn.py:54:        stream.pump(s, loads[0])
src/tinystar/ffn.py:66:        stream.pump(s, loads[1])
src/tinystar/ffn.py:75:        stream.pump(s, loads[2])
src/tinystar/attend.py:133:        stream.pump(s, loads)
src/schedule.py:23:    values = stablelm_load.cache(sl.values, ins["stablelm_v_past"], 2)
src/schedule.py:27:        load.over(sl.w[2])
src/lstm/cell.py:7:    both = p.w_in[:, 0:2, :]
src/lstm/cell.py:8:    s.dve.mark(s.lanes.nc.vector.tensor_tensor(both, both, p.w_in[:, FT:KT, :], Alu.add))
src/lstm/cell.py:9:    s.done(s.dve, p.w_in)
src/lstm/cell.py:22:            nc.tensor.matmul(out, lhsT=p.w_in[:, k, q * P:(q + 1) * P], rhs=p.xs[i][:, steps[0]:steps[-1] + 1, k, :], start=i > 0 and q % 2 == 0 and k == 0, stop=False,
src/lstm/cell.py:27:    s.done(s.pe, p.w_in, p.b_in, p.xs[i], c.ones, arena.pairs[i % 2])
src/lstm/plan.py:25:        self.w_in = raw.take("ls_w_in", [P, KT, 4 * P], BF16)
src/lstm/load.py:17:    return [gate_columns(c.pid, p.w_back, ins["lstm_w_back"]), gate_columns(c.pid, p.w_in, ins["lstm_w_in"]), *h0, Load(p.c0, (p.c0[:], c0)),
src/stablelm/attend.py:78:            values, at = p.values[b // CHUNK], b % PER * 8
src/stablelm/attend.py:84:        s.done(s.pe, p.px[g], self.arena.pairs[2 + g // 2], *p.values[2 * g:2 * g + 2])
src/stablelm/heads.py:29:        nc.tensor.matmul(ps, lhsT=p.ht[:, k, :], rhs=p.w[n][:, k, :], start=k == 0, stop=False)
src/stablelm/heads.py:31:    s.give(p.w[n].name, s.pe, k)
src/stablelm/heads.py:34:    s.done(s.pe, p.ht, p.w[n], p.bias, c.ones, arena.pairs[3])
~~~

The lines show heads.py 29 as the matching read of w[n], line 31 as its credit, and duet.py 51 calling pump(3) before qkv(2); w_in is last driven at line 49, before values reach raw 0. Does moving the two copies over w_v behind qkv(2) let their claim find the credit and pass the check?

The message names PE's matmul read of sl_wv (heads.py 29, project(2)) against the earlier-issued SP DMA write of sl_v6 (stream.py 39, called from pump in step7). Both tensors lie at ring 54 KB. With 39 loads sent before Duet and three per piece, the last piece sends indices 60-62; values start at 49, so 61 and 62 are values[12:14]. They are declared over(sl.w[2]), but pump(3) opens the piece at duet.py 51, before qkv(2) gives the credit at heads.py 31, so claim finds nothing and SP does not wait for the w_v matmuls. The change from pump(2) to pump(3), with the load counts, set it off: formerly 59 loads were sent by then and these copies went out in the queries Section.

~~~diff
--- a/src/duet.py
+++ b/src/duet.py
@@ -48,7 +48,7 @@
             (self.pump(3), self.by_step(6), self.by_step(7), self.drive(3, low), self.turned, self.turn(4)),
             (self.pump(3), self.own_inputs(3), self.drive(3, high), self.qkv(0), self.turn(5)),
             (self.pump(3), self.project(1), self.qkv(1), self.turn(5)),
-            (self.pump(3), self.project(2), self.qkv(2), self.rotate),
+            (self.pump(1), self.project(2), self.qkv(2), self.pump(2), self.rotate),
         )
     def sends(self):
         ls, sl, gather = self.ls, self.sl, self.exchange.gather
~~~

The race between sl_wv and sl_v6 should disappear, because index 60 still goes out first while 61 and 62 claim the credit of the last w_v matmul before SP starts them. The check likely passes; the bn_aggr over unequal columns and the bank reuse in the last tail remain unread.

~~~text
tile_stack_tinystar_lstm_stablelm.py: 35 modules, 1527 lines
Relative error of output 0 in the simulator: 4.513e-03
Relative error of output 1 in the simulator: 4.838e-03
Relative error of output 2 in the simulator: 5.945e-03
1 passed
~~~

## Why

In src/duet.py the last piece called pump(3) before qkv(2). By the counts, that pump sent loads 60 to 62, and 61 and 62 are values[12:14], which fill sl_v6 at ring 54 KB, where sl_wv lies. heads.py gives the sl_wv credit after project(2)'s matmuls, so claim found none and SP did not wait for them. By 02-tile.md, Tile adds no waits between the instructions of a tile_critical body. The check raised RaceCondition: PE's read of sl_wv against SP's DMA write of sl_v6 on ring1. With only those two copies moved behind qkv(2), it passed.

In these versions, issuing the sl_v6 copies before qkv(2) in its Section raced; issuing them afterwards, behind the claimed credit there or in the later queries Section, held.

Read before the verdict: src/common/order.py:1-80, src/common/stream.py:1-80, src/schedule.py:1-60, src/stablelm/plan.py:1-60, src/lstm/plan.py:1-60, src/tinystar/plan.py:1-60, src/duet.py:6-80, src/stablelm/heads.py:1-60, src/lstm/steps.py:1-60.
